# Will this change to a Trainium2 kernel pass its check?

The kernel runs 3 model parts in a row (pe, gru, lumina) on the 8 cores of one Trainium2 chip. It is written with Tile and Bass and kept as a source tree under src/, which a build step joins into one file. The check builds it, runs it in the instruction-level simulator with the race detector on, and compares the outputs with a reference. The source before the change passes.

## The change

~~~diff
--- a/src/common/consts.py
+++ b/src/common/consts.py
@@ -3,7 +3,7 @@
 from src.common.names import ALU, BF, F32, P
 ROWS = (
     ("k_mats", 0, (P, 4, P), BF, "start", "end"),
-    ("k_minus", 1024, (P, P), F32, "start", "end"),
+    ("k_minus", 1024, (P, P), BF, "start", "end"),
     ("k_neghalf", 3200, (P, 1), F32, "start", "end"),
     ("k_eps", 3232, (P, 4), F32, "start", "end"),
 )
@@ -19,7 +19,7 @@
 def load(k, batch):
     nc, sb = k.nc, k.sb
     packed = nc.inline_tensor(tables(), name="const_tables")
-    minus = nc.inline_tensor((-np.eye(P)).astype(np.float32), name="const_minus")
+    minus = nc.inline_tensor((-np.eye(P)).astype(ml_dtypes.bfloat16), name="const_minus")
     batch.load(nc.scalar, sb.k_mats[:, :, :].rearrange("p a b -> p (a b)"), packed[:, :])
     batch.load(nc.scalar, sb.k_minus[:, :], minus[:, :])
     nc.gpsimd.memset(sb.k_neghalf[:, :], -0.5)
--- a/src/common/rope.py
+++ b/src/common/rope.py
@@ -23,25 +23,19 @@
             cols = ps[:, 4 * i * P : (4 * i + angles.shape[1]) * P]
             self.copied = k.act.mark(nc.scalar.copy(out, cols.rearrange("p (t c b) -> p t c b", c=8, b=16)))
 class Turn:
-    cos = sin = done = turned = None
-def rotate(k, raw, raw_mark, n, cos, sin, bank, bank_free, t1, t2, before, outs, adder):
+    turned = sin = done = None
+def rotate(k, raw, raw_mark, n, cos, sin, bank, bank_free, t1, t2, outs):
     nc, sb, r = k.nc, k.sb, Turn()
-    r.adder = adder
     ps = sb.bank(bank)[:, 0:n]
-    for line in (k.pe, k.pool):
-        line.after(*raw_mark)
+    k.pe.after(*raw_mark)
     k.pe.after(*bank_free)
     r.turned = k.pe.mark(nc.tensor.matmul(ps, lhsT=sb.k_turn[:, :], rhs=raw, start=True, stop=True))
-    if before:
-        k.pool.after(before.adder, before.done)
-        k.dve.after(before.adder, before.done)
-    r.cos = k.pool.mark(nc.gpsimd.tensor_mul(t1, raw, cos))
+    k.dve.after(*raw_mark)
+    nc.vector.tensor_mul(t1, raw, cos)
     k.dve.after(k.pe, r.turned)
-    r.sin = k.dve.mark(nc.vector.tensor_mul(t2, ps, sin))
-    adder.after(k.pool, r.cos)
-    adder.after(k.dve, r.sin)
+    r.sin = k.dve.chain(nc.vector.tensor_mul(t2, ps, sin))
     for rows, dst in outs:
-        inst = adder.e.tensor_tensor(out=dst, in0=t1[rows], in1=t2[rows], op=ALU.add)
-        r.done = k.pool.chain(inst) if adder is k.pool else k.dve.mark(inst)
+        inst = nc.vector.tensor_tensor(out=dst, in0=t1[rows], in1=t2[rows], op=ALU.add)
+    r.done = k.dve.mark(inst)
     return r
 
--- a/src/lumina/mod.py
+++ b/src/lumina/mod.py
@@ -22,8 +22,8 @@
     for c in range(KC):
         inst = nc.tensor.matmul(sb.bank(BANK)[:, j : j + 1], lhsT=w[:, c, at * P : (at + 1) * P], rhs=sb.l_silu[:, c : c + 1], start=(c == 0), stop=(c == KC - 1))
     return inst
-def columns(k, silu, first, count):
-    for j in range(first, first + count):
+def columns(k, silu, blocks):
+    for j in blocks:
         inst = chunk(k, j, silu)
     return k.pe.mark(inst)
 def send(k, mark):
--- a/src/lumina/plan.py
+++ b/src/lumina/plan.py
@@ -42,7 +42,7 @@
     ("l_PT", V0 + 35328, (P, 3, 2, 256), BF, "l_att", "l_att"),
     ("l_lnr", V0 + 38400, (P, 2, 256), F32, "l_att", "l_att"),
     ("l_rl", V0 + 40448, (P, 2, 256), F32, "l_att", "l_att"),
-    ("l_m2", V0 + 42496, (P, 6), F32, "l_att", "l_att"),
+    ("l_m2", V0 + 42496, (P, 6), BF, "l_att", "l_att"),
     ("l_mix", V0 + 42528, (P, 2, 256), BF, "l_att", "l_wo"),
     ("l_send", V0 + 43552, (P, 8, 12, 32), BF, "l_wo", "l_down"),
     ("l_x2", V0 + 18432, (P, 12, 32), F32, "l_wo", "l_down"),
--- a/src/lumina/project.py
+++ b/src/lumina/project.py
@@ -58,6 +58,6 @@
         if i == 1:
             v = values(k, 1, h)
         k.dve.after(k.act, tables)
-        turns[i] = rope.rotate(k, sb.l_qg[:, i], (k.dve, normed[i]), TOKENS, sb.l_cosT[:, :], sb.l_sinT[:, :], i, (k.dve, normed[i]), sb.l_t1[:, i], sb.l_t2[:, i], None, plan[i][1], k.dve)
+        turns[i] = rope.rotate(k, sb.l_qg[:, i], (k.dve, normed[i]), TOKENS, sb.l_cosT[:, :], sb.l_sinT[:, :], i, (k.dve, normed[i]), sb.l_t1[:, i], sb.l_t2[:, i], plan[i][1])
     return turns, v
 
--- a/src/pe/attention.py
+++ b/src/pe/attention.py
@@ -60,11 +60,7 @@
         k.x.scatter(f"mix{j}", sb.pe_mixall[:, :, own : own + each], sb.pe_mix[:, :, own : own + each])
 def run(k, p):
     s = State()
-    last = len(CHUNKS) - 1
-    for i in range(len(CHUNKS)):
-        for which in range(2):
-            k.pe.after(p.turns[i, which].adder, p.turns[i, which].done)
-    k.pe.after(k.dve, p.values[last])
+    k.pe.after(k.dve, p.values[len(CHUNKS) - 1])
     k.pe.after(k.pool, p.blank)
     tables.use(k, tables.ATTENTION)
     maxes = [call for job in JOBS for call in max_units(k, s, job)]
--- a/src/pe/first.py
+++ b/src/pe/first.py
@@ -3,7 +3,7 @@
 from src.pe.config import CHUNKS, TILES, columns
 LAST = {3: 0, 7: 1, 9: 2}
 ROTATE = {8: 0, 10: 1, 12: 2}
-ANGLES = {6: 0, 9: 1, 11: 2}
+ANGLES = {5: 0, 7: 1, 8: 2}
 IDLE = {1: 3, 2: 3, 3: 3, 7: 2, 9: 2}
 def blank(k):
     nc, sb = k.nc, k.sb
@@ -41,7 +41,7 @@
             angles.add(k, [(sb.pe_angn[:, a, c[0] : c[0] + c[1]], columns(out, c)) for a, out in enumerate((sb.pe_cosT, sb.pe_sinT))])
         i = ROTATE.get(t)
         if i is not None:
-            project.turn(k, p, i, CHUNKS[i], angles.copied, k.dve if i == 2 else k.pool)
+            project.turn(k, p, i, CHUNKS[i], angles.copied)
             project.values(k, p, i, CHUNKS[i], marks[i][2], bias)
         i = LAST.get(t - 1)
         if i is not None:
--- a/src/pe/layer.py
+++ b/src/pe/layer.py
@@ -29,8 +29,7 @@
     for key, out, in_ in (*load.output_weights(k), *load.up_weights(k), *load.down_weights(k)[:4]):
         k.stream.push(key, out, in_)
     projected = first.run(k, loads)
-    for which in range(2):
-        k.sp.after(projected.turns[2, which].adder, projected.turns[2, which].done)
+    k.sp.after(k.dve, projected.turns[2, 1].done)
     load.own_rows(k, loads.own)
     for key, out, in_ in load.down_weights(k)[4:]:
         k.stream.push(key, out, in_, [(k.dve, k.norms.rows[TILES - 1])])
@@ -47,12 +46,14 @@
     def idle(i):
         if i == 0:
             k.pe.after(k.dve, s.divided[2, 1])
-            k.mod = mod.columns(k, silu, 0, 9)
+            mod.columns(k, silu, (6, 7))
+            warm(k, 6, 4)
         else:
-            warm(k, 6, 8)
-            mod.send(k, k.mod)
+            k.mod = mod.columns(k, silu, (8, 0, 1, 2, 3, 4, 5))
+            warm(k, 6, 4)
     h2 = output.run(k, x_mark, s, idle)
     tables.use(k, tables.GELU)
+    mod.send(k, k.mod)
     act, x2_mark = mlp.up(k, h2)
     tables.use(k, tables.GATES)
     for line in (k.act, k.dve):
--- a/src/pe/plan.py
+++ b/src/pe/plan.py
@@ -27,7 +27,7 @@
     ("pe_PT0", A0, (P, 10, 512), BF, "att", "att"),
     ("pe_PT1", A0 + 10240, (P, 10, 512), BF, "att", "att"),
     ("pe_m2", A0 + 20480, (P, 2, 4, 2), F32, "att", "att"),
-    ("pe_m1", A0 + 20608, (P, 2, 4), F32, "att", "att"),
+    ("pe_m1", A0 + 20608, (P, 2, 4), BF, "att", "att"),
     ("pe_ln", A0 + 20672, (P, 512), F32, "att", "att"),
     ("pe_rl", A0 + 22720, (P, 512), F32, "att", "att"),
     ("pe_mix", A0 + 24768, (P, 8, 160), BF, "att", "wo"),
--- a/src/pe/project.py
+++ b/src/pe/project.py
@@ -53,23 +53,21 @@
     for which, bank in enumerate((BANK_Q, BANK_K)):
         k.act.after(k.pe, marks[which])
         before = s.turns.get((i - 1, which))
-        if before:
-            k.act.after(k.pool, before.cos)
+        k.act.after(k.dve, before.sin if before else None)
         s.raw[i, which] = k.act.mark(
             k.nc.scalar.activation(out=k.sb.pe_qb[:, which, 0:n], in_=k.sb.bank(bank)[:, 0:n], func=ACT.Identity, bias=k.sb.v_cqk[:, which : which + 1], scale=1.0)
         )
-def turn(k, s, i, chunk, tables, adder):
+def turn(k, s, i, chunk, tables):
     sb = k.sb
     _, _, t0, n, _, _ = chunk
     cols = slice(t0, t0 + n)
-    k.pool.after(k.act, tables)
     k.dve.after(k.act, tables)
     for which, dst in enumerate((sb.pe_qa, sb.pe_ka)):
         outs = [(slice(0, 64), dst[0:64, 0, cols]), (slice(64, 128), dst[0:64, 1, cols])]
         before = s.turns.get((i - 1, which))
         s.turns[i, which] = rope.rotate(
             k, sb.pe_qb[:, which, 0:n], (k.act, s.raw[i, which]), n, sb.pe_cosT[:, cols], sb.pe_sinT[:, cols], BANKS_TURN[which],
-            (k.dve, before.sin if before else None), sb.pe_t1[:, which, 0:n], sb.pe_t2[:, which, 0:n], before, outs, adder,
+            (k.dve, before.sin if before else None), sb.pe_t1[:, which, 0:n], sb.pe_t2[:, which, 0:n], outs,
         )
 def values(k, s, i, chunk, mark, bias):
     nc, sb = k.nc, k.sb
~~~

## Review

The change touches constants, rope rotation, modulation columns and attention waits. Which files make up src/, so that the places behind these names can be opened?

~~~text
$ wc -l src/*
    1 src/NAME
  206 src/build.py
   34 src/common/arena.py
   30 src/common/consts.py
   26 src/common/exchange.py
   29 src/common/lines.py
    7 src/common/names.py
   43 src/common/norm.py
   19 src/common/results.py
   46 src/common/rope.py
   13 src/common/sections.py
   49 src/common/softmax.py
   23 src/common/stream.py
    6 src/common/tables.py
   57 src/common/vectors.py
    4 src/common/warm.py
    5 src/gru/config.py
   30 src/gru/layer.py
   18 src/gru/load.py
   21 src/gru/output.py
   23 src/gru/plan.py
   27 src/gru/state.py
   98 src/gru/steps.py
   44 src/lumina/attention.py
   10 src/lumina/config.py
   64 src/lumina/enter.py
   31 src/lumina/layer.py
   22 src/lumina/load.py
   51 src/lumina/mlp.py
   38 src/lumina/mod.py
   45 src/lumina/output.py
   68 src/lumina/plan.py
   62 src/lumina/project.py
   19 src/lumina/reduce.py
   35 src/main.py
   88 src/pe/attention.py
   13 src/pe/config.py
   51 src/pe/first.py
   63 src/pe/layer.py
   32 src/pe/load.py
   60 src/pe/mlp.py
   42 src/pe/norm.py
   49 src/pe/output.py
   45 src/pe/plan.py
   84 src/pe/project.py
   34 src/schedule.py
 1865 total
~~~

The listing showed src/common/lines.py with 29 lines. What do mark, chain and after do in it, and which of them makes an engine wait for its own earlier write?

~~~text
$ cat -n src/common/lines.py | sed -n '1,29p'
1	class Line:
2	    def __init__(self, tc, engine, name):
3	        self.e, self.name = engine, name
4	        self.sem = tc.alloc_semaphore(f"line_{name}")
5	        self.n = 0
6	        self.seen = {}
7	    def mark(self, inst):
8	        inst.then_inc(self.sem, 1)
9	        self.n += 1
10	        return self.n
11	    def chain(self, inst):
12	        value = self.mark(inst)
13	        self.after(self, value)
14	        return value
15	    def after(self, line, value):
16	        if value and self.seen.get(line.name, 0) < value:
17	            self.e.wait_ge(line.sem, value)
18	            self.seen[line.name] = value
19	class Batch:
20	    def __init__(self, tc, name):
21	        self.name, self.sem, self.n = name, tc.alloc_semaphore(f"batch_{name}"), 0
22	    def load(self, engine, out, in_):
23	        engine.dma_start(out=out, in_=in_).then_inc(self.sem, 16)
24	        self.n += 16
25	        return self
26	    def done(self, line):
27	        if line.seen.get(self.name, 0) < self.n:
28	            line.e.wait_ge(self.sem, self.n)
29	            line.seen[self.name] = self.n
~~~

In src/common/lines.py, mark increments a line's semaphore, after waits on a line, and chain (line 13) makes the engine wait for its own mark. In src/pe/project.py, raw for chunk i waits on the previous cos only if the previous turn already exists, and the change substitutes sin. In what order does src/pe/first.py issue raw, turn and the angle tables?

~~~text
$ cat -n src/pe/first.py | sed -n '1,51p'
1	from src.common import rope, tables
2	from src.pe import norm, project
3	from src.pe.config import CHUNKS, TILES, columns
4	LAST = {3: 0, 7: 1, 9: 2}
5	ROTATE = {8: 0, 10: 1, 12: 2}
6	ANGLES = {6: 0, 9: 1, 11: 2}
7	IDLE = {1: 3, 2: 3, 3: 3, 7: 2, 9: 2}
8	def blank(k):
9	    nc, sb = k.nc, k.sb
10	    k.pool.chain(nc.gpsimd.memset(sb.pe_va[:, :, 64:192], 1.0))
11	    k.pool.chain(nc.gpsimd.memset(sb.pe_qa[64:128, :, :], 0.0))
12	    return k.pool.chain(nc.gpsimd.memset(sb.pe_ka[64:128, :, :], 1.0))
13	def run(k, loads):
14	    sb = k.sb
15	    n, p = norm.Norm(), project.Chunks()
16	    p.blank = blank(k)
17	    tables.use(k, tables.GATES)
18	    loads.consts.done(k.pe)
19	    angles = rope.Tables(sb.pe_angx, project.BANK_SPARE)
20	    norm.stats(k, n, 0, loads.x[0])
21	    norm.rows(k, n, 0)
22	    norm.stats(k, n, 1, loads.x[1])
23	    norm.rows(k, n, 1)
24	    norm.scale(k, n, 0)
25	    norm.turn(k, n, 0, (0, 1), project.BANK_SPARE, 10)
26	    marks = {}
27	    for t in range(2, TILES + 3):
28	        if t < TILES:
29	            norm.stats(k, n, t, loads.x[t])
30	            norm.rows(k, n, t)
31	        if t - 1 < TILES:
32	            norm.scale(k, n, t - 1)
33	            k.pe.after(k.act, angles.copied)
34	            norm.turn(k, n, t - 1, (0, 1), project.BANK_SPARE, IDLE.get(t - 1, 0))
35	        if t == 3:
36	            scaled, bias = project.fold(k, loads.qkv, loads.early)
37	        i = ANGLES.get(t)
38	        if i is not None:
39	            loads.angles.done(k.pool)
40	            c = CHUNKS[i]
41	            angles.add(k, [(sb.pe_angn[:, a, c[0] : c[0] + c[1]], columns(out, c)) for a, out in enumerate((sb.pe_cosT, sb.pe_sinT))])
42	        i = ROTATE.get(t)
43	        if i is not None:
44	            project.turn(k, p, i, CHUNKS[i], angles.copied, k.dve if i == 2 else k.pool)
45	            project.values(k, p, i, CHUNKS[i], marks[i][2], bias)
46	        i = LAST.get(t - 1)
47	        if i is not None:
48	            marks[i] = project.products(k, p, i, CHUNKS[i], [(k.act, n.copied[t - 1]), (k.dve, scaled)])
49	            project.raw(k, p, i, CHUNKS[i][3], marks[i])
50	    k.norms, p.last, p.angles = n, marks[2][2], angles.copied
51	    return p
~~~

In src/pe/first.py, turn for chunks 0 and 1 at t 8 and 10 precedes raw for the next chunk, no raw follows turn for chunk 2 at t 12, and line 33 lets PE wait on angles.copied before norm.turn. Which bank, weights and waits does src/lumina/mod.py use per column?

~~~text
$ cat -n src/lumina/mod.py | sed -n '1,38p'
1	from src.common import vectors
2	from src.common.names import ACT, P
3	from src.lumina.config import GAIN_A, GAIN_M, KC
4	BANK = 7
5	def vector(k, which, c=0, count=1):
6	    at = KC * which + c
7	    return k.sb.l_mod[:, :, :].rearrange("p r j -> p (r j)")[:, at : at + count]
8	def condition(k, cols):
9	    nc, sb = k.nc, k.sb
10	    cond = vectors.col(k, "lumina_cond", 0, KC)
11	    k.act.after(*cols)
12	    k.pool.after(*cols)
13	    k.pool.after(k.act, k.act.mark(nc.scalar.activation(out=sb.l_th[:, :], in_=cond, func=ACT.Tanh, scale=0.5)))
14	    k.pool.chain(nc.gpsimd.tensor_mul(sb.l_c0[:, :], sb.l_th[:, :], cond))
15	    k.pool.chain(nc.gpsimd.tensor_add(sb.l_c0[:, :], sb.l_c0[:, :], cond))
16	    return k.pool.mark(nc.gpsimd.tensor_scalar_mul(sb.l_silu[:, :], sb.l_c0[:, :], 0.5))
17	def chunk(k, j, silu):
18	    nc, sb = k.nc, k.sb
19	    w, key, at = (sb.l_w_mod0, "l_mod1", j) if j < 6 else (sb.l_w_mod1, "l_mod0", j - 6) if j < 8 else (sb.l_w_mod2, "l_mod2", 0)
20	    k.pe.after(k.pool, silu)
21	    k.stream.wait(k.pe, key)
22	    for c in range(KC):
23	        inst = nc.tensor.matmul(sb.bank(BANK)[:, j : j + 1], lhsT=w[:, c, at * P : (at + 1) * P], rhs=sb.l_silu[:, c : c + 1], start=(c == 0), stop=(c == KC - 1))
24	    return inst
25	def columns(k, silu, first, count):
26	    for j in range(first, first + count):
27	        inst = chunk(k, j, silu)
28	    return k.pe.mark(inst)
29	def send(k, mark):
30	    nc, sb = k.nc, k.sb
31	    k.dve.after(k.pe, mark)
32	    k.pool.after(k.dve, k.dve.mark(nc.vector.tensor_add(sb.l_modown[:, :], sb.bank(BANK)[:, 0:9], vectors.col(k, "lumina_b_mod", 0, 9))))
33	    k.x.gather("mod", sb.l_mod[:, :, :], sb.l_modown[:, :])
34	def gains(k):
35	    nc, sb = k.nc, k.sb
36	    k.x.arrived(k.dve, "mod")
37	    nc.vector.tensor_scalar_add(sb.l_g1[:, :], vector(k, GAIN_A, 0, KC), 1.0)
38	    return k.dve.mark(nc.vector.tensor_scalar_add(sb.l_g2[:, :], vector(k, GAIN_M, 0, KC), 1.0))
~~~

In src/lumina/mod.py line 19, columns 0 to 5 read l_w_mod0 under key l_mod1 and columns 6 and 7 read l_w_mod1 under key l_mod0. In src/pe/layer.py, what surrounds idle, send and the own_rows load?

~~~text
$ cat -n src/pe/layer.py | sed -n '1,63p'
1	from src.common import consts, tables, vectors
2	from src.common.lines import Batch
3	from src.common.warm import warm
4	from src.gru import layer as gru_layer
5	from src.lumina import layer as lumina_layer
6	from src.lumina import load as lumina_load
7	from src.lumina import mod
8	from src.pe import attention, first, load, mlp, output, project
9	from src.pe.config import TILES
10	class Loads:
11	    def __init__(self, k):
12	        tc = k.tc
13	        self.early, self.late, self.consts, self.qkv = (Batch(tc, n) for n in ("early", "late", "consts", "qkv"))
14	        self.angles, self.own = Batch(tc, "angles"), Batch(tc, "own")
15	        self.x = [Batch(tc, f"x{t}") for t in range(TILES)]
16	def start(k):
17	    loads = Loads(k)
18	    load.x_tiles(k, loads.x)
19	    consts.load(k, loads.consts)
20	    load.projection_weights(k, loads.qkv)
21	    vectors.load_early(k, loads.early)
22	    load.angles(k, loads.angles)
23	    vectors.load_late(k, loads.late)
24	    return loads
25	def run(k):
26	    nc, sb = k.nc, k.sb
27	    loads = start(k)
28	    loads.x[TILES - 1].done(k.sp)
29	    for key, out, in_ in (*load.output_weights(k), *load.up_weights(k), *load.down_weights(k)[:4]):
30	        k.stream.push(key, out, in_)
31	    projected = first.run(k, loads)
32	    for which in range(2):
33	        k.sp.after(projected.turns[2, which].adder, projected.turns[2, which].done)
34	    load.own_rows(k, loads.own)
35	    for key, out, in_ in load.down_weights(k)[4:]:
36	        k.stream.push(key, out, in_, [(k.dve, k.norms.rows[TILES - 1])])
37	    for key, out, in_ in lumina_load.mod_weights(k)[:1]:
38	        k.stream.push(key, out, in_, [(k.pe, projected.last)])
39	    k.pe.after(k.act, projected.angles)
40	    k.cols = vectors.turn(k, loads.late, project.BANK_SPARE)
41	    silu = mod.condition(k, (k.pool, k.cols))
42	    s = attention.run(k, projected)
43	    warm(k, 5, 12)
44	    x_mark = output.own_transposed(k, loads.own, (2, 3), (s.max_ring.read[s.max_ring.count - 1],) * 2)
45	    for key, out, in_ in lumina_load.mod_weights(k)[1:]:
46	        k.stream.push(key, out, in_, [(k.dve, x_mark)])
47	    def idle(i):
48	        if i == 0:
49	            k.pe.after(k.dve, s.divided[2, 1])
50	            k.mod = mod.columns(k, silu, 0, 9)
51	        else:
52	            warm(k, 6, 8)
53	            mod.send(k, k.mod)
54	    h2 = output.run(k, x_mark, s, idle)
55	    tables.use(k, tables.GELU)
56	    act, x2_mark = mlp.up(k, h2)
57	    tables.use(k, tables.GATES)
58	    for line in (k.act, k.dve):
59	        k.x.departed(line, k.x.sent)
60	    gru_layer.prefetch(k)
61	    lumina_layer.prefetch_early(k)
62	    entry = gru_layer.Entry(k, gru_layer.small_loads(k, [(k.pe, k.wo_done)]))
63	    return mlp.down(k, act, x2_mark, entry.chunk), entry
~~~

In src/pe/layer.py, mod.send moves from idle (line 53) to after output.run (line 54), and columns split over both idle slots; the sp wait at line 33 guards own_rows. How does src/pe/output.py use banks, idle and exchanges?

~~~text
$ cat -n src/pe/output.py | sed -n '1,49p'
1	from src.common import norm, vectors
2	from src.common.names import ALU, P
3	from src.pe.config import EPS, KC, OWN, WIDTH
4	BANKS = (0, 1, 2, 3)
5	BANKS_NORM = (4, 5)
6	def own_transposed(k, batch, banks, free):
7	    nc, sb = k.nc, k.sb
8	    batch.done(k.pe)
9	    for half in range(2):
10	        ps = sb.bank_bf(banks[half])[:, 0 : 4 * OWN].rearrange("p (k t) -> p k t", k=4)
11	        k.pe.after(*free[half])
12	        for i in range(4):
13	            c = 4 * half + i
14	            nc.tensor.transpose(ps[:, i, 0:P], sb.pe_xo[:, 0, c * P : (c + 1) * P], sb.k_ident[:, :])
15	            inst = nc.tensor.transpose(ps[:, i, P:OWN], sb.pe_xo[0:32, 1, c * P : (c + 1) * P], sb.k_ident[0:32, 0:32])
16	        k.dve.after(k.pe, k.pe.mark(inst))
17	        mark = k.dve.mark(nc.vector.tensor_copy(sb.pe_xT[:, 4 * half : 4 * half + 4], ps))
18	    return mark
19	def run(k, x_mark, attention, idle):
20	    nc, sb = k.nc, k.sb
21	    bias = sb.v_bols[:, :].unsqueeze(2).broadcast_to([P, KC, OWN])
22	    k.dve.after(k.dve, x_mark)
23	    k.dve.after(k.pool, k.cols)
24	    for h in range(2):
25	        k.dve.after(k.pe, attention.weighed[2, h, 9])
26	    added = k.dve.mark(nc.vector.tensor_tensor(out=sb.pe_x2[:, :, :], in0=sb.pe_xT[:, :, :], in1=bias, op=ALU.add))
27	    for j in range(3):
28	        k.x.arrived(k.pe, f"mix{j}")
29	    for i in range(2):
30	        k.stream.wait(k.pe, f"w_o{i}")
31	    k.pe.after(k.dve, x_mark)
32	    read, parts = {}, []
33	    for m in range(KC):
34	        ps = sb.bank(BANKS[m % 4])[:, 0:OWN]
35	        k.pe.after(k.dve, read.get(m - 4))
36	        for r in range(KC):
37	            inst = nc.tensor.matmul(ps, lhsT=sb.w_o[:, r, m * P : (m + 1) * P], rhs=sb.pe_mixall[:, r], start=(r == 0), stop=(r == KC - 1))
38	        k.dve.after(k.pe, k.pe.mark(inst))
39	        k.dve.after(k.dve, added)
40	        read[m] = k.dve.mark(
41	            nc.vector.scalar_tensor_tensor(out=sb.pe_x2[:, m], in0=ps, scalar=vectors.col(k, "pe_ls_a", m), in1=sb.pe_x2[:, m], op0=ALU.mult, op1=ALU.add)
42	        )
43	        k.act.after(k.dve, read[m])
44	        parts.append((sb.pe_x2b[:, m], k.act, k.act.mark(nc.scalar.copy(sb.pe_x2b[:, m], sb.pe_x2[:, m]))))
45	    k.wo_done = k.pe.n
46	    return norm.feature_norm(
47	        k, sb.pe_x2[:, :, :], read[KC - 1], parts, sb.pe_c[:, :, :], sb.pe_sq[:, :, :], sb.pe_rstd[:, 1], sb.pe_rstd[:, 0], KC, OWN, WIDTH,
48	        sb.k_eps[:, 0:1], BANKS_NORM, sb.pe_h2[:, :, :], lambda i: vectors.col(k, "pe_g_m", i), lambda i: vectors.col(k, "pe_b_m", i), idle,
49	    )
~~~

In src/pe/output.py, banks 0 to 3 hold the products and banks 4 and 5 the norm, so bank 7 of mod is untouched in those lines. Where does feature_norm in src/common/norm.py call idle, and which PE and vector work follows each call?

~~~text
$ cat -n src/common/norm.py | sed -n '1,43p'
1	from src.common.names import ACT, ALU, P
2	def affine(k, line, out, x, scale, shift):
3	    if line is k.act:
4	        return line.mark(k.nc.scalar.activation(out=out, in_=x, func=ACT.Identity, scale=scale, bias=shift))
5	    return line.mark(k.nc.vector.tensor_scalar(out=out, in0=x, scalar1=scale, scalar2=shift, op0=ALU.mult, op1=ALU.add))
6	def sums(k, parts, bank, n):
7	    ps = k.sb.bank(bank)[:, 0:n]
8	    for i, (part, line, mark) in enumerate(parts):
9	        k.pe.after(line, mark)
10	        inst = k.nc.tensor.matmul(ps, lhsT=k.sb.k_ones[:, :], rhs=part, start=(i == 0), stop=(i == len(parts) - 1))
11	    return k.pe.mark(inst)
12	def root(k, bank, n, mark, width, eps, ln, rstd):
13	    nc = k.nc
14	    k.act.after(k.pe, mark)
15	    m = k.act.mark(nc.scalar.activation(out=ln, in_=k.sb.bank(bank)[:, 0:n], func=ACT.Ln, scale=1.0 / width, bias=eps))
16	    k.act.after(k.act, m)
17	    m = k.act.mark(nc.scalar.activation(out=rstd, in_=ln, func=ACT.Exp, scale=-0.5))
18	    return m
19	def feature_norm(k, x, x_mark, parts, c, sq, ln, rstd, chunks, n, width, eps, banks, out, gain, bias, idle=None):
20	    nc, sb = k.nc, k.sb
21	    total = sums(k, parts, banks[0], n)
22	    mean = sb.bank(banks[0])[:, 0:n].unsqueeze(1).broadcast_to([P, chunks, n])
23	    k.dve.after(k.pe, total)
24	    k.dve.after(k.dve, x_mark)
25	    centred = k.dve.mark(nc.vector.scalar_tensor_tensor(out=c, in0=mean, scalar=-1.0 / width, in1=x, op0=ALU.mult, op1=ALU.add))
26	    if idle:
27	        idle(0)
28	    k.act.after(k.dve, centred)
29	    half = chunks // 2
30	    squares = []
31	    for a, b in ((0, half), (half, chunks)):
32	        m = k.act.mark(nc.scalar.activation(out=sq[:, a:b], in_=c[:, a:b], func=ACT.Square))
33	        squares += [(sq[:, i], k.act, m) for i in range(a, b)]
34	    total = sums(k, squares, banks[1], n)
35	    if idle:
36	        idle(1)
37	    m = root(k, banks[1], n, total, width, eps, ln, rstd)
38	    k.dve.after(k.act, m)
39	    k.dve.after(k.dve, centred)
40	    m = k.dve.chain(nc.vector.tensor_mul(c, c, rstd.unsqueeze(1).broadcast_to([P, chunks, n])))
41	    k.act.after(k.dve, m)
42	    marks = [(line, affine(k, line, out[:, i], c[:, i], gain(i), bias(i))) for i, line in ((i, (k.dve, k.act)[i % 2]) for i in range(chunks))]
43	    return marks[-2:]
~~~

src/common/norm.py calls idle(0) before the squares and idle(1) after their sums, so the columns of idle(1) stand on PE behind the sums whose mark root awaits, and send now follows the whole norm. How does src/common/softmax.py use k_minus, in terms of engine and operand?

~~~text
$ cat -n src/common/softmax.py | sed -n '1,49p'
1	from src.common.names import ACT, AXIS, P
2	class Pass:
3	    def __init__(self, banks):
4	        self.banks, self.count, self.written, self.read = banks, 0, {}, {}
5	    def take(self, k):
6	        u = self.count
7	        self.count += 1
8	        if u >= len(self.banks):
9	            k.pe.after(*self.read[u - len(self.banks)])
10	        return u, self.banks[u % len(self.banks)]
11	def max_unit(k, ring, q, keys, k0, n, out):
12	    nc = k.nc
13	    u, bank = ring.take(k)
14	    ps = k.sb.bank(bank, 2)
15	    for at in range(0, n, 512):
16	        m = min(512, n - at)
17	        inst = nc.tensor.matmul(ps[:, at : at + m], lhsT=q, rhs=keys[:, k0 + at : k0 + at + m], start=True, stop=True)
18	    ring.written[u] = k.pe.mark(inst)
19	    k.dve.after(k.pe, ring.written[u])
20	    ring.read[u] = (k.dve, k.dve.mark(nc.vector.reduce_max(out=out, in_=ps[:, 0:n], axis=AXIS.X)))
21	def max_rows(k, m, mark, count, ring, q_row):
22	    nc = k.nc
23	    u, bank = ring.take(k)
24	    ps = k.sb.bank(bank)[64:65, 0 : count * P]
25	    k.pe.after(k.dve, mark)
26	    for i in range(count):
27	        inst = nc.tensor.matmul(ps[:, i * P : (i + 1) * P], lhsT=m[:, i : i + 1], rhs=k.sb.k_minus[:, :], start=True, stop=True)
28	    ring.written[u] = k.pe.mark(inst)
29	    k.act.after(k.pe, ring.written[u])
30	    ring.read[u] = (k.act, k.act.mark(nc.scalar.copy(q_row, ps)))
31	    return ring.read[u][1]
32	def score_unit(k, ring, q, keys, n, scale, probs, probs_free):
33	    nc = k.nc
34	    u, bank = ring.take(k)
35	    ps = k.sb.bank(bank)[:, 0:n]
36	    ring.written[u] = k.pe.mark(nc.tensor.matmul(ps, lhsT=keys, rhs=q, start=True, stop=True))
37	    k.act.after(k.pe, ring.written[u])
38	    k.act.after(*probs_free)
39	    ring.read[u] = (k.act, k.act.mark(nc.scalar.activation(out=probs, in_=ps, func=ACT.Exp, scale=scale)))
40	    return ring.read[u][1]
41	def value_unit(k, out, values, probs, probs_mark, first, last):
42	    k.pe.after(k.act, probs_mark)
43	    return k.pe.mark(k.nc.tensor.matmul(out, lhsT=values, rhs=probs, start=first, stop=last))
44	def halves(odd):
45	    return (slice(64, 128), slice(0, 64)) if odd else (slice(0, 64), slice(64, 128))
46	def log(k, out, sums):
47	    return k.nc.scalar.activation(out=out, in_=sums, func=ACT.Ln)
48	def inverse(k, out, logs):
49	    return k.nc.scalar.activation(out=out, in_=logs, func=ACT.Exp, scale=-1.0)
~~~

src/common/softmax.py line 27 multiplies m by k_minus. Where are sends, arrivals, departures and behind arguments, and who uses k_minus, pe_m1 and l_m2?

~~~text
$ grep -rnE 'k\.x\.|behind|k_minus|pe_m1|l_m2|wo_done|low_precision' src
src/pe/output.py:28:        k.x.arrived(k.pe, f"mix{j}")
src/pe/output.py:45:    k.wo_done = k.pe.n
src/pe/layer.py:59:        k.x.departed(line, k.x.sent)
src/pe/layer.py:62:    entry = gru_layer.Entry(k, gru_layer.small_loads(k, [(k.pe, k.wo_done)]))
src/pe/plan.py:30:    ("pe_m1", A0 + 20608, (P, 2, 4), F32, "att", "att"),
src/pe/attention.py:22:        m = sb.pe_m1[:, h, 0:tiles]
src/pe/attention.py:60:        k.x.scatter(f"mix{j}", sb.pe_mixall[:, :, own : own + each], sb.pe_mix[:, :, own : own + each])
src/schedule.py:32:        k.x.departed(k.pool, k.x.sent)
src/common/results.py:9:        k.x.send(key, self.buf[:, at : at + n, :], src, repeat="R p f -> S R p f")
src/common/results.py:13:            k.x.arrived(line, key)
src/common/consts.py:6:    ("k_minus", 1024, (P, P), F32, "start", "end"),
src/common/consts.py:24:    batch.load(nc.scalar, sb.k_minus[:, :], minus[:, :])
src/common/exchange.py:6:    def send(self, key, dst, src, behind=None, **pattern):
src/common/exchange.py:7:        if behind:
src/common/exchange.py:8:            self.arrived(*behind)
src/common/exchange.py:14:    def gather(self, key, dst, src, behind=None):
src/common/exchange.py:15:        return self.send(key, dst, src, behind, repeat="R p f -> S p R f")
src/common/exchange.py:16:    def scatter(self, key, dst, src, behind=None):
src/common/exchange.py:17:        return self.send(key, dst, src, behind, rearrange="R p S f -> S p R f")
src/common/softmax.py:27:        inst = nc.tensor.matmul(ps[:, i * P : (i + 1) * P], lhsT=m[:, i : i + 1], rhs=k.sb.k_minus[:, :], start=True, stop=True)
src/lumina/reduce.py:6:    k.x.departed(line, free)
src/lumina/reduce.py:8:def exchange(k, key, spreads, behind):
src/lumina/reduce.py:11:    k.x.scatter(key, k.sb.l_recv[:, :, :], k.sb.l_send[:, :, :, :].rearrange("p s m t -> p s (m t)"), (k.pool, behind))
src/lumina/reduce.py:14:    k.x.arrived(k.pe, key)
src/lumina/output.py:43:    k.x.gather("h2", sb.l_h2all[:, :, :, :].rearrange("p r c t -> p r (c t)"), sb.l_h2[:, :, :].rearrange("p c t -> p (c t)"), (k.pool, "att"))
src/lumina/layer.py:31:    return mlp.run(k, x2, k.x.sent)
src/lumina/mlp.py:8:    k.x.arrived(k.pe, "h2")
src/lumina/plan.py:45:    ("l_m2", V0 + 42496, (P, 6), F32, "l_att", "l_att"),
src/lumina/plan.py:61:    "k_mats", "k_eps", "k_minus", "v_cols", "pe_y0", "g_w_o", "g_hC", "g_b_o", "g_y1", "l_mod", "l_g1", "l_g2", "l_nall", "l_hT", "l_cosT", "l_sinT",
src/lumina/plan.py:62:    "l_sq", "l_rs", "l_ln", "l_qg", "l_t1", "l_t2", "l_qa", "l_ka", "l_va", "l_PT", "l_lnr", "l_rl", "l_m2", "l_mix", "l_send", "l_recv", "l_w_qkv",
src/lumina/mod.py:33:    k.x.gather("mod", sb.l_mod[:, :, :], sb.l_modown[:, :])
src/lumina/mod.py:36:    k.x.arrived(k.dve, "mod")
src/lumina/enter.py:15:def norm_and_send(k, g, rows_mark, behind):
src/lumina/enter.py:34:    k.x.gather("nall", sb.l_nall[:, :, :, :].rearrange("p r c t -> p r (c t)"), sb.l_nT[:, :, :].rearrange("p c t -> p (c t)"), (k.pool, behind))
src/lumina/enter.py:59:        k.x.arrived(line, "nall")
src/lumina/attention.py:15:        maxima[h] = k.dve.mark(nc.vector.reduce_max(out=sb.l_m2[:, 2 * h : 2 * h + 2], in_=ps.rearrange("p (t n) -> p t n", t=TILES), axis=AXIS.X))
src/lumina/attention.py:18:        rows[h] = softmax.max_rows(k, sb.l_m2[:, 2 * h : 2 * h + 2], maxima[h], TILES, ring, sb.l_qa[64:65, h])
~~~

The mod send has no behind and its key is awaited at src/lumina/mod.py line 36; k_minus is read at softmax.py line 27 in these matches. mlp.up follows the moved mod.send. Which banks, engines and waits does src/pe/mlp.py use at its start, and does bank 7 appear before the vector read of it in mod.send is done?

~~~text
$ cat -n src/pe/mlp.py | sed -n '1,60p'
1	from src.common import vectors
2	from src.common.names import ACT, ALU, P
3	from src.pe.config import HIDDEN, KC, OWN
4	from src.pe.plan import DN_HEAD
5	HC = HIDDEN // P
6	BANKS = (0, 1, 2, 3, 6, 7, 4, 5)
7	BANKS_ROWS = (4, 7)
8	def up(k, ready):
9	    nc, sb = k.nc, k.sb
10	    act = {}
11	    for line, mark in ready:
12	        k.pe.after(line, mark)
13	    for j in range(HC):
14	        ps = sb.bank(BANKS[j % 8])[:, 0:OWN]
15	        if j % 4 == 0:
16	            k.stream.wait(k.pe, f"w_up{j // 4}")
17	        k.pe.after(k.act, act.get(j - 8))
18	        for c in range(KC):
19	            inst = nc.tensor.matmul(ps, lhsT=sb.w_up[:, j // 4, c, (j % 4) * P : (j % 4 + 1) * P], rhs=sb.pe_h2[:, c], start=(c == 0), stop=(c == KC - 1))
20	        k.act.after(k.pe, k.pe.mark(inst))
21	        act[j] = k.act.mark(nc.scalar.activation(out=sb.pe_hid[:, j], in_=ps, func=ACT.Gelu_apprx_tanh, bias=vectors.col(k, "pe_b_up", j), scale=1.0))
22	        if j % 4 == 3:
23	            k.up_done[j // 4] = k.pe.n
24	    bias = sb.v_bdls[:, :].unsqueeze(2).broadcast_to([P, KC, OWN])
25	    k.dve.after(*ready[0])
26	    return act, k.dve.mark(nc.vector.tensor_tensor(out=sb.pe_x2[:, :, :], in0=sb.pe_x2[:, :, :], in1=bias, op=ALU.add))
27	def down(k, act, x2_mark, follow):
28	    nc, sb = k.nc, k.sb
29	    y = {}
30	    for m in range(KC):
31	        ps = sb.bank(BANKS[m % 4])[:, 0:OWN]
32	        k.pe.after(k.act, act[24 + m % 4])
33	        k.pe.after(k.dve, y.get(m - 4))
34	        for j in range(HC):
35	            if m == 0:
36	                k.pe.after(k.act, act[j])
37	                if j % 4 == 0:
38	                    k.stream.wait(k.pe, f"w_dn{j // 4}")
39	            w = sb.w_dn[:, j] if j < DN_HEAD else sb.w_dn_tail[:, j - DN_HEAD]
40	            inst = nc.tensor.matmul(ps, lhsT=w[:, m * P : (m + 1) * P], rhs=sb.pe_hid[:, j], start=(j == 0), stop=(j == HC - 1))
41	        k.dve.after(k.pe, k.pe.mark(inst))
42	        k.dve.after(k.dve, x2_mark)
43	        y[m] = k.dve.mark(
44	            nc.vector.scalar_tensor_tensor(out=sb.pe_y0[:, m], in0=ps, scalar=vectors.col(k, "pe_ls_m", m), in1=sb.pe_x2[:, m], op0=ALU.mult, op1=ALU.add)
45	        )
46	        follow(m, y[m])
47	    k.down_done = k.pe.n
48	    return y
49	def rows(k, y):
50	    nc, sb = k.nc, k.sb
51	    a, b = sb.bank_bf(BANKS_ROWS[0]), sb.bank_bf(BANKS_ROWS[1])[0:32]
52	    for m in range(KC):
53	        k.pe.after(k.dve, y[m])
54	        nc.tensor.transpose(a[:, m * P : (m + 1) * P], sb.pe_y0[:, m, 0:P], sb.k_ident[:, :])
55	        inst = nc.tensor.transpose(b[:, m * P : (m + 1) * P], sb.pe_y0[:, m, P:OWN], sb.k_ident[:, :])
56	    turned = k.pe.mark(inst)
57	    k.act.after(k.pe, turned)
58	    k.dve.after(k.pe, turned)
59	    wide = k.act.mark(nc.scalar.copy(sb.pe_y0n[:, 0], a))
60	    return wide, k.dve.mark(nc.vector.tensor_copy(sb.pe_y0n[0:32, 1], b))
~~~

src/pe/mlp.py line 6 gives j 5 bank 7, and lines 11 to 17 wait on ready, w_up and act; ready comes from norm.py line 43, before the moved vector read of bank 7. Does src/schedule.py give Tile one section around this code, leaving order to hand-made semaphores?

~~~text
$ cat -n src/schedule.py | sed -n '1,34p'
1	from src.common.results import Rows
2	from src.common.sections import passage, trunk
3	from src.gru import layer as gru
4	from src.lumina import enter, plan
5	from src.lumina import layer as lumina
6	from src.pe import layer as pe
7	from src.pe import mlp
8	def run(k):
9	    sb = k.sb
10	    y0, y1, y2 = Rows(k, "y0", 160, 1024), Rows(k, "y1", 96, 768), Rows(k, "y2", 32, 1536)
11	    with trunk(k, "trunk"):
12	        y, entry = pe.run(k)
13	        lumina.prefetch_late(k)
14	        beside = lumina.Beside(k)
15	        def rows_of_y0():
16	            wide, narrow = mlp.rows(k, y)
17	            y0.send(k, 0, 128, sb.pe_y0n[:, 0], (k.act, wide))
18	            y0.send(k, 128, 32, sb.pe_y0n[0:32, 1], (k.dve, narrow))
19	            return (k.act, wide), (k.dve, narrow)
20	        g, late, early = gru.run(k, entry, beside.calls(rows_of_y0))
21	        x = enter.norm_and_send(k, g, late, y0.pieces[-1])
22	        y1.send(k, 64, 32, sb.g_y1[0:32, 1], (k.act, late))
23	        y0.arrived(k, k.sp)
24	    y0.store(k, k.outs[0], 10, 0)
25	    with passage(k, "heads", plan.HEADS_USE, (y1.buf,)):
26	        lumina.heads(k, early, beside.angles, x, y1)
27	        y1.arrived(k, k.sp)
28	    y1.store(k, k.outs[1], 6, 0)
29	    with passage(k, "tail", plan.TAIL_USE, (y2.buf,)):
30	        rows = lumina.tail(k, x)
31	        y2.send(k, 0, 32, sb.l_yn[:, :], (k.act, rows))
32	        k.x.departed(k.pool, k.x.sent)
33	        y2.arrived(k, k.sp)
34	    y2.store(k, k.outs[2], 2, 0)
~~~

The section helper decides what Tile sees. How does src/common/sections.py, listed with 13 lines, declare the tiles used by a block?

~~~text
$ cat -n src/common/sections.py | sed -n '1,13p'
1	from contextlib import contextmanager
2	def trunk(k, name):
3	    return k.tc.tile_critical(name=name)
4	@contextmanager
5	def passage(k, name, uses, buffers=()):
6	    fin = k.tc.alloc_semaphore(f"fin_{name}")
7	    lines = (k.pe, k.act, k.dve, k.pool, k.sp)
8	    done = {(fin, len(lines)): [*k.sb.whole(uses), *(b[:, :, :] for b in buffers)]}
9	    with k.tc.tile_critical(name=name, done=done):
10	        yield
11	        for line in lines:
12	            line.after(line, line.n)
13	            line.e.nop().then_inc(fin, 1)
~~~

The whole of pe.run lies in one critical trunk (schedule.py line 11). The moved read of bank 7 meets the bank 7 matmul of mlp.up without a wait. Does the check report that pair?

## Verdict

1. The change puts the PE rotations on vector, makes k_minus, pe_m1 and l_m2 BF, moves ANGLES, splits mod.columns and moves mod.send behind output.run.
2. Rotation: the chained sin (lines.py 11-14) follows cos on vector; raw waits on it. values(2) follows turn(2) (first.py 44-45), so the attention wait likely covers the turns.
3. BF maxima: softmax.py line 27 multiplies m by k_minus; both operands change together.
4. Columns: mod.py line 19 keeps each column's key.
5. Heaviest: mod.send reads bank 7 on vector (mod.py line 32). Before, it ran in idle(1), ahead of the vector affine of chunk 6 (norm.py 42-43), whose mark PE awaits at mlp.py 11-12; that closed the read.
6. Now the read follows that affine. In mlp.up, j=5 takes BANKS[5]=7. PE waits on ready, w_up0 and w_up1, and act.get(-3), which is None. None covers the vector read, and the trunk is one critical section. PE overwrites bank 7, unordered with the read: data race.

Forecast: data race.

## The check

~~~text
tile_stack_pe_gru_lumina.py: 44 modules, 1693 lines
E   concourse.bass_interp.WorkerRaceCondition: Worker process crashed during simulation: 1 (exit code 1), 2 (exit code 1), 3 (exit code 1), 4 (exit code 1), 5 (exit code 1), 6 (exit code 1), 7 (exit code 1), 8 (exit code 1)
E   Worker 1 raised bass_rust.PsumBankConflict: PSUM bank conflict (core 0): PE WRITE(psum_banks) and the earlier DVE READ(psum_banks) both use PSUM bank 7, partitions 0-31, and nothing orders them: the earlier instruction is DVE instruction #150 and engine PE is only synchronized with DVE instructions through #149. Two engines may not access one 2048-byte PSUM bank within the same 32-partition quadrant at the same time, reads included and whether or not their bytes overlap (here partitions 0-127 on DVE and 0-127 on PE): the bank is one single-ported RAM per partition and the hardware does not arbitrate. On trn2 the NEFF runs to completion and NRT reports TRAINIUM_NC_ERROR_TYPE_PSUM_COLLISION (NRT_EXEC_COMPLETED_WITH_ERR, code 1004), a colliding read can return corrupted data and a colliding Activation or DVE write is mostly dropped; measured for every pairing of a PE write, an Activation read or write and a DVE read or write in one block, clean across quadrants and across banks. Order the two with a semaphore wait, or put them on different banks. (neuron-cc's scheduler fences such p
E   Prior Instruction I-1791 : DVE TensorTensor wait:S[line_pe]>=211 out=[dt.float32@timed_kernel/l_modown_181_set:[[9, 128], [1, 9]]] in=[dt.float32@psum_banks_set+3584:[[4096, 128], [1, 9]], dt.float32@timed_kernel/v_cols_106_set+80:[[128, 128], [1, 9]]] op=AluOpType.add  update:S[line_dve]++1 layer=timed_kernel
E   Current Instruction I-1847 :  PE Matmult out=[dt.float32@psum_banks_set+3584:[[4096, 128], [1, 160]]] in=[dt.bfloat16@timed_kernel/pe_h2_150_set:[[1280, 128], [1, 160]], dt.bfloat16@timed_kernel/w_up_118_set+4224:[[32768, 128], [1, 128]]] start_tensor_calc=True stop_tensor_calc=False tile_size=(128, 128) tile_position=(0, 0)  layer=timed_kernel
E   Prior READ AP: PhysicalAccessPattern(ap=[[4096, 128], [1, 9]], offset=3584, dtype=dt.float32, dynamic_ap_info=None, memref='psum_banks', memsetref='psum_banks_set', shape_register=None, bass_ap=None)
E   Current WRITE AP: PhysicalAccessPattern(ap=[[4096, 128], [1, 160]], offset=3584, dtype=dt.float32, dynamic_ap_info=None, memref='psum_banks', memsetref='psum_banks_set', shape_register=None, bass_ap=None)
E   Prior Instruction Traceback:
E     File "test_sim_stack_pe_gru_lumina.py", line 1161, in test_tile_stack_pe_gru_lumina
E       _rtest()
E     File "test_sim_stack_pe_gru_lumina.py", line 867, in test_tile_stack_pe_gru_lumina
E       _ret = tile_stack_pe_gru_lumina_kernel(tc, ins, outs)
E     File "src/main.py:35, in tile_stack_pe_gru_lumina_kernel
E       schedule__run(k)
E     File "src/schedule.py:12, in schedule__run
E       y, entry = pe_layer__run(k)
E     File "src/pe/layer.py:56, in pe_layer__run
E       lumina_mod__send(k, k.mod)
E     File "src/lumina/mod.py:32, in lumina_mod__send
E       k.pool.after(k.dve, k.dve.mark(nc.vector.tensor_add(sb.l_modown[:, :], sb.bank(lumina_mod__BANK)[:, 0:9], common_vectors__col(k, "lumina_b_mod", 0, 9))))
E   Current Instruction Traceback:
E     File "test_sim_stack_pe_gru_lumina.py", line 1161, in test_tile_stack_pe_gru_lumina
E       _rtest()
E     File "test_sim_stack_pe_gru_lumina.py", line 867, in test_tile_stack_pe_gru_lumina
E       _ret = tile_stack_pe_gru_lumina_kernel(tc, ins, outs)
E     File "src/main.py:35, in tile_stack_pe_gru_lumina_kernel
E       schedule__run(k)
E     File "src/schedule.py:12, in schedule__run
E       y, entry = pe_layer__run(k)
E     File "src/pe/layer.py:57, in pe_layer__run
E       act, x2_mark = pe_mlp__up(k, h2)
E     File "src/pe/mlp.py:19, in pe_mlp__up
E       inst = nc.tensor.matmul(ps, lhsT=sb.w_up[:, j // 4, c, (j % 4) * common_names__P : (j % 4 + 1) * common_names__P], rhs=sb.pe_h2[:, c], start=(c == 0), stop=(c == pe_config__KC - 1))
E   (The other workers' errors are in this exception's `raised`, and on stderr.)
1 failed
~~~

## Finding the cause

The check answered yes: it names PE against vector in bank 7, from src/pe/layer.py lines 56 and 57, with PE synchronized one vector instruction short. Does a PE wait on the vector mark of mod.send, placed ahead of mlp.up, cure the conflict?

PsumBankConflict names a PE write and an earlier vector read of bank 7, with nothing ordering them. The read is the tensor_add in mod.send (src/lumina/mod.py line 32), vector instruction #150; the write is the j=5 matmul of mlp.up (src/pe/mlp.py line 19), since BANKS[5] is 7 on line 6. PE is synchronized with vector through #149: its last such wait is on ready (mlp.py lines 11-12), which holds the affine mark from norm.py line 43. Before the change, send ran inside idle(1) at norm.py line 36, ahead of that affine, so the wait covered the read. The change moved mod.send to src/pe/layer.py line 56, after output.run, so the read follows the awaited mark and lost its cover.

~~~diff
--- a/src/pe/layer.py
+++ b/src/pe/layer.py
@@ -54,6 +54,7 @@
     h2 = output.run(k, x_mark, s, idle)
     tables.use(k, tables.GELU)
     mod.send(k, k.mod)
+    k.pe.after(k.dve, k.dve.n)
     act, x2_mark = mlp.up(k, h2)
     tables.use(k, tables.GATES)
     for line in (k.act, k.dve):
~~~

The check likely passes: mod.send marks its tensor_add on the vector line, so k.dve.n is that mark, and PE waits for it before the first matmul of mlp.up. The columns that the read awaits stand earlier on PE, so no cycle is expected, and send stays behind the norm.

~~~text
tile_stack_pe_gru_lumina.py: 44 modules, 1694 lines
Relative error of output 0 in the simulator: 2.944e-03
Relative error of output 1 in the simulator: 3.911e-03
Relative error of output 2 in the simulator: 4.379e-03
1 passed
~~~

## Why

The change moved mod.send in src/pe/layer.py from idle(1) to after output.run. Its tensor_add (src/lumina/mod.py line 32) reads PSUM bank 7 on vector, and the j=5 matmul in src/pe/mlp.py writes that bank on PE. PE's wait on ready takes the vector affine mark from src/common/norm.py, which the read preceded before the change and followed after it. The check raised PsumBankConflict: the read was DVE instruction #150, while PE was synchronized only through #149. With k.pe.after(k.dve, k.dve.n) added after mod.send, and the rest of the change kept, the check passed. In these versions, the order on bank 7 held where PE's wait on line_dve reached the mark of mod.send's read or a later one before the mlp.up write, and failed where it stopped at an earlier mark.

Read before the verdict: src/common/lines.py:1-29, src/pe/first.py:1-51, src/lumina/mod.py:1-38, src/pe/layer.py:1-63, src/pe/output.py:1-49, src/common/norm.py:1-43, src/common/softmax.py:1-49, src/pe/mlp.py:1-60, src/schedule.py:1-34, src/common/sections.py:1-13.
